# Will this change to a Trainium2 kernel pass its check?

The kernel runs 3 model parts in a row (aimv2, helium, llama1b) on the 8 cores of one Trainium2 chip. It is written with Tile and Bass and kept as a source tree under src/, which a build step joins into one file. The check builds it, runs it in the instruction-level simulator with the race detector on, and compares the outputs with a reference. The source before the change passes.

## The change

~~~diff
--- a/src/common/arena.py
+++ b/src/common/arena.py
@@ -20,7 +20,7 @@
     rows=(0, 1, 2, 3), q=4, k=5, v=6, table=7,
     scores=(0, 1, 2, 3), weights=(4, 7), mix=(5, 6), project=(7, 1, 2, 3),
     gate=(4, 4, 6, 4), up=(5, 5, 7, 5), hidden=(0, 1), down=((6, 7), (2, 3), (2, 3), (2, 3)),
-    fold=(2, 6, 2, 0), out=(2, 3, 3, 3),
+    fold=(2, 6, 2, 2), out=(2, 3, 3, 3),
 )
 HELIUM = SimpleNamespace(
     norm=(1, 0), raw=(6, 6, 4), swapped=(7, 7, 5), scores=((6, 7), (6, 7), (4, 5)), weights=(0, 1), project=(2, 6, 7),
--- a/src/schedule.py
+++ b/src/schedule.py
@@ -73,8 +73,8 @@
         (gains.turn, 4, 2), (weights, a, 0), (warm, 6, 1), (copy, a, 0, act), (warm, 4, 3),
         (project, a, 1), (send_x1, a, 1), gain(dve, a.wg, range(3)), (mix, a, 0),
         (project, a, 2), (send_x1, a, 2), (send_mix, a, 0), gain(dve, a.wg, range(3, 8)), gain(act, a.wu, range(2)),
-        (project, a, 3), (send_x1, a, 3), gain(dve, a.wu, range(4, 8)), gain(act, a.wu, range(2, 4)), (warm, 4, 6),
-        (sq, a, 1, dve), (h_loads.load_front, b, [a.x1R[1]]),
+        (project, a, 3), (send_x1, a, 3), (h_loads.load_front, b, [a.x1s[3]]), (l_loads.load_cache, c, "k", [0], [a.x1s[3]]), gain(dve, a.wu, range(4, 8)), gain(act, a.wu, range(2, 4)), (warm, 4, 6),
+        (sq, a, 1, dve),
         (up, a, 1, 0), (sums, a, 1), (roots, a, 1), (up, a, 1, 1), (activate, a, 1),
         (up, a, 2, 0), (sq, a, 2, dve), (turn, a, 1), (h_weights.twice, b), (sums, a, 2), (roots, a, 2), (warm, 2, 1),
         (down, a, 1, dve, act), (send_down, a, 1),
@@ -91,7 +91,7 @@
     swap, values, table, rotate, own = h_qkv.swap, h_qkv.values, h_norm.table, h_qkv.rotate, h_project.own_columns
     mix = lambda t: [(h_att.mix, b, t, 0), (h_att.mix, b, t, 1), (h_att.send, b, t)]
     return [
-        (sq, a, b, 0, act), (h_loads.load_back, b, [a.zR[0]]), (l_loads.load_queries, c, [a.zR[0]]), (l_loads.load_cache, c, "k", [0], [a.zR[0]]),
+        (sq, a, b, 0, act), (h_loads.load_back, b, [a.zR[0]]), (l_loads.load_queries, c, [a.zR[0]]),
         (products, a, b, 0, 0), (sums, b, 0), (roots, b, 0), (products, a, b, 0, 1), (rounded, b, 0), (values, b, 0), (swap, b, 0), (table, b, 0),
         (turn, a, 3), (rotate, b, 0), (own, a, b, 0), (warm, 4, 3),
         (scores, b, 0, 0), (scores, b, 0, 1), (exponents, b, 0, 0), (exponents, b, 0, 1), (fold, a, 2), (send_z, a, 2), (warm, 4, 3), (divide, b, 0, 0), (weights, b, 0, 0, dve), (warm, 4, 1),
@@ -100,18 +100,18 @@
         (up, a, 0, 1), (a_up.activate, a, 0), keys[1], (a_fold.rows, a, 1), (turn, a, 0), (warm, 3, 1),
         (h_project.run, b, 0), (l_loads.load_front, c, [b.mixR[0]]), (l_loads.load_cache, c, "k", [1], [b.mixR[0]]),
         (sq, a, b, 1, dve), (l_enter.pick, b, c), (l_enter.send, c), (products, a, b, 1, 0), (sums, b, 1), (roots, b, 1), (products, a, b, 1, 1),
-        (rounded, b, 1), (values, b, 1), (swap, b, 1), (table, b, 1), (rotate, b, 1), (own, a, b, 1), (fold, a, 3), (send_z, a, 3), keys[2],
-        (scores, b, 1, 0), (scores, b, 1, 1),
+        (rounded, b, 1), (values, b, 1), (swap, b, 1), (table, b, 1), (rotate, b, 1), (own, a, b, 1), (fold, a, 3), (send_z, a, 3),
+        (scores, b, 1, 0), (scores, b, 1, 1), (a_fold.rows, a, 2), (a_fold.rows, a, 3),
         (l_enter.gain, c), (l_loads.load_cache, c, "v", [0, 1], [c.xR]), (l_loads.load_back, c, [c.xR]), (exponents, b, 1, 0), (exponents, b, 1, 1),
         (l_qkv.products, c, 0), (l_enter.sums, c), (l_enter.roots, c), (l_qkv.tables, c), (l_qkv.scale_tables, c), (divide, b, 1, 0), (divide, b, 1, 1),
-        (l_qkv.products, c, 1), (l_qkv.rotate, c), (weights, b, 1, 0, act), (weights, b, 1, 1, act), keys[3],
-        (l_scores.spread, c), *mix(1), (warm, 2, 1), (l_scores.scores, c), (sq, a, b, 2, dve),
+        (l_qkv.products, c, 1), (l_qkv.rotate, c), (weights, b, 1, 0, act), (weights, b, 1, 1, act), keys[2], keys[3],
+        (l_scores.spread, c), *mix(1), (outputs.send_first, a, b), (warm, 2, 1), (l_scores.scores, c), (sq, a, b, 2, dve),
         (l_scores.exponents, c), (products, a, b, 2, 0), (sums, b, 2), (roots, b, 2), (products, a, b, 2, 1), (l_scores.divide, c), (rounded, b, 2),
         (l_mix.turn, c), (table, b, 2), (swap, b, 2), (values, b, 2),
         (l_mix.values, c), (rotate, b, 2), (own, a, b, 2), (warm, 6, 2), (l_mix.lift, c), (l_mix.send, c),
         (scores, b, 2, 0), (scores, b, 2, 1), (exponents, b, 2, 0), (exponents, b, 2, 1), (down, a, 0, dve, act), (send_down, a, 0), (warm, 2, 2),
         (divide, b, 2, 0), (divide, b, 2, 1), (weights, b, 2, 0, dve), (weights, b, 2, 1, act), *mix(2),
-        (a_fold.rows, a, 2), (a_fold.rows, a, 3), (outputs.send_first, a, b), (outputs.store_first, a, b),
+        (outputs.store_first, a, b),
         (h_project.run, b, 1), (l_project.run, b, c), (fold, a, 0), (a_fold.rows, a, 0), (warm, 3, 2), (h_project.run, b, 2),
         (outputs.send_last, a, b, c), (outputs.store_last, a, b, c),
     ]
~~~

## Review

The diff changes the fold entry of a slot table in src/common/arena.py and moves loads, keys, rows and send_first in src/schedule.py. First hunk: what do the fold numbers mean, and which other entries of that table name the same slots?

~~~text
$ cat -n src/common/arena.py | sed -n '1,60p'
1	from types import SimpleNamespace
2	from src.common.types import BF16, F32, P
3	SLAB = 207 * 1024
4	BANKS = 8
5	K = 1024
6	ENTRY, ENTRY_KEYS, ENTRY_END = 0, 16 * K, 24 * K
7	WEIGHTS1, WEIGHTS1_END = 24 * K, 49 * K
8	WORK1, WORK1_END = 49 * K, 88 * K
9	SOFTMAX1 = WORK1
10	HEADS1 = WORK1 + 8 * K
11	HIDDEN1, HIDDEN1_END = WORK1 + 12 * K, WORK1 + 12 * K + 7040
12	DOWN1 = WORK1_END - 11 * K
13	WEIGHTS2, WEIGHTS2_END = 88 * K, 112 * K
14	TWIN2, TWIN2_END = WEIGHTS2 + 8 * K, WEIGHTS2 + 16 * K
15	WORK2, WORK2_END = 112 * K, 132 * K
16	CONSTS, CONSTS_END = 132 * K, 136 * K
17	RECEIVE, RECEIVE_END = 136 * K, 206 * K
18	assert RECEIVE_END <= SLAB
19	AIMV2 = SimpleNamespace(
20	    rows=(0, 1, 2, 3), q=4, k=5, v=6, table=7,
21	    scores=(0, 1, 2, 3), weights=(4, 7), mix=(5, 6), project=(7, 1, 2, 3),
22	    gate=(4, 4, 6, 4), up=(5, 5, 7, 5), hidden=(0, 1), down=((6, 7), (2, 3), (2, 3), (2, 3)),
23	    fold=(2, 6, 2, 0), out=(2, 3, 3, 3),
24	)
25	HELIUM = SimpleNamespace(
26	    norm=(1, 0), raw=(6, 6, 4), swapped=(7, 7, 5), scores=((6, 7), (6, 7), (4, 5)), weights=(0, 1), project=(2, 6, 7),
27	)
28	LLAMA1B = SimpleNamespace(chain=3, qkv=2, past=2, values=2, keys=(6, 7, 4, 5))
29	class Arena:
30	    def __init__(self, nc, stack):
31	        self.nc = nc
32	        self.slab = stack.enter_context(nc.sbuf_tensor("slab", [P, SLAB // 2], BF16))
33	        self.base = nc.sbuf_base - SLAB
34	        self.bank = [stack.enter_context(nc.psum_tensor(f"bank{i}", [P, 512], F32)) for i in range(BANKS)]
35	        self.used = {}
36	    def place(self, name, shape, dtype, at, end=SLAB):
37	        size = 2 if dtype == BF16 else 4
38	        for n in shape[1:]:
39	            size *= n
40	        assert at % 64 == 0 and at + size <= end, (name, at, size, end)
41	        tensor = self.nc.alloc_sbuf_tensor_at(name, list(shape), dtype, offset=self.base + at)
42	        self.used[name] = (at, at + size)
43	        return tensor, -(-(at + size) // 64) * 64
44	    def lay(self, places, at, end, prefix=""):
45	        out = {}
46	        for name, (shape, dtype) in places.items():
47	            out[name], at = self.place(prefix + name, shape, dtype, at, end)
48	        return out, at
49	def wide(bank):
50	    return bank.bitcast(BF16)
~~~

The numbers are PSUM banks: fold[3] moves from bank 0 to bank 2, which lines 23 to 28 also give to fold[0], fold[2], out[0], HELIUM.project[0], LLAMA1B.qkv, past and values. Hazards so far: bank 2 shared while live, loads moved earlier, keys and send_first reordered. What does src/schedule.py, the other file of the diff, order around these steps?

~~~text
$ cat -n src/schedule.py | sed -n '50,125p'
50	        (gains.turn, 7, 1), CUT,
51	        (turn, a, 1), (copy, a, 1, dve), (squares, a, 1), (turn, a, 2), (copy, a, 2, dve), (squares, a, 2),
52	        (turn, a, 3), (copy, a, 3, dve), (squares, a, 3), (warm, 7, 1), (a_norm.roots, a),
53	        (a_loads.load_own, a),
54	        (consts.rest,), (h_weights.constants, b), CUT,
55	    ]
56	def aimv2(k, a, b, c):
57	    act, dve = k.act, k.dve
58	    scores, exponents, weights, copy, mix, send_mix = a_att.scores, a_att.exponents, a_att.weights, a_att.copy, a_att.mix, a_att.send
59	    project, send_x1 = a_project.run, a_project.send
60	    gain = lambda lane, w, tiles: (a_up.gains, a, lane, w, tiles)
61	    scale = lambda lane, half, tiles: (h_weights.scale, b, lane, half, tiles)
62	    sq, up, sums, roots = a_up.squares, a_up.products, a_up.sums, a_up.roots
63	    activate, turn, down, send_down = a_up.activate, a_up.turn, a_down.run, a_down.send
64	    queries, keys, values = a_qkv.copy_queries, a_qkv.copy_keys, a_qkv.copy_values
65	    return [
66	        (a_qkv.gains_qk, a), (a_qkv.gains_v, a), (a_norm.diagonals, a), (a_qkv.products_qk, a),
67	        (a_qkv.products_v, a, range(6)), (queries, a, 1, 1), (keys, a), (queries, a, 2, 2),
68	        (scores, a, 1), (a_qkv.products_v, a, (6, 7)), (scores, a, 2), (scores, a, 3), (exponents, a, 1), (values, a),
69	        (queries, a, 0, 1), (scores, a, 0), (exponents, a, 2),
70	        (warm, 4, 2), (weights, a, 1), (exponents, a, 3), (warm, 5, 2), (copy, a, 1, dve), (mix, a, 1), (send_mix, a, 1),
71	        (weights, a, 2), (warm, 6, 1), (copy, a, 2, act), (exponents, a, 0), (mix, a, 2), (send_mix, a, 2),
72	        (weights, a, 3), (warm, 5, 2), (copy, a, 3, dve), (mix, a, 3), (send_mix, a, 3),
73	        (gains.turn, 4, 2), (weights, a, 0), (warm, 6, 1), (copy, a, 0, act), (warm, 4, 3),
74	        (project, a, 1), (send_x1, a, 1), gain(dve, a.wg, range(3)), (mix, a, 0),
75	        (project, a, 2), (send_x1, a, 2), (send_mix, a, 0), gain(dve, a.wg, range(3, 8)), gain(act, a.wu, range(2)),
76	        (project, a, 3), (send_x1, a, 3), gain(dve, a.wu, range(4, 8)), gain(act, a.wu, range(2, 4)), (warm, 4, 6),
77	        (sq, a, 1, dve), (h_loads.load_front, b, [a.x1R[1]]),
78	        (up, a, 1, 0), (sums, a, 1), (roots, a, 1), (up, a, 1, 1), (activate, a, 1),
79	        (up, a, 2, 0), (sq, a, 2, dve), (turn, a, 1), (h_weights.twice, b), (sums, a, 2), (roots, a, 2), (warm, 2, 1),
80	        (down, a, 1, dve, act), (send_down, a, 1),
81	        (up, a, 2, 1), scale(dve, 0, range(8)), (activate, a, 2), (sq, a, 3, act), (up, a, 3, 0), scale(act, 1, (0,)),
82	        (sums, a, 3), (roots, a, 3), (turn, a, 2), (project, a, 0), scale(dve, 1, (5, 6, 7)), (warm, 2, 2),
83	        (a_fold.run, a, 1), (a_fold.send, a, 1), (send_x1, a, 0), scale(act, 1, (1, 2, 3)), (down, a, 2, act, act), (send_down, a, 2), scale(act, 1, (4,)),
84	        (h_weights.add_up, b, (0, 1, 2, 3, 5, 6, 7, 4)), (up, a, 3, 1), (h_weights.angles, b, (7, 6)), (activate, a, 3), (warm, 7, 3),
85	    ]
86	def helium(k, a, b, c):
87	    act, dve = k.act, k.dve
88	    scores, exponents, divide, weights, keys = h_att.scores, h_att.exponents, h_att.divide, h_att.weights, l_cache.steps(k, c)
89	    up, turn, down, send_down, fold, send_z = a_up.products, a_up.turn, a_down.run, a_down.send, a_fold.run, a_fold.send
90	    sq, products, sums, roots, rounded = h_norm.squares, h_qkv.products, h_norm.sums, h_norm.roots, h_qkv.rounded
91	    swap, values, table, rotate, own = h_qkv.swap, h_qkv.values, h_norm.table, h_qkv.rotate, h_project.own_columns
92	    mix = lambda t: [(h_att.mix, b, t, 0), (h_att.mix, b, t, 1), (h_att.send, b, t)]
93	    return [
94	        (sq, a, b, 0, act), (h_loads.load_back, b, [a.zR[0]]), (l_loads.load_queries, c, [a.zR[0]]), (l_loads.load_cache, c, "k", [0], [a.zR[0]]),
95	        (products, a, b, 0, 0), (sums, b, 0), (roots, b, 0), (products, a, b, 0, 1), (rounded, b, 0), (values, b, 0), (swap, b, 0), (table, b, 0),
96	        (turn, a, 3), (rotate, b, 0), (own, a, b, 0), (warm, 4, 3),
97	        (scores, b, 0, 0), (scores, b, 0, 1), (exponents, b, 0, 0), (exponents, b, 0, 1), (fold, a, 2), (send_z, a, 2), (warm, 4, 3), (divide, b, 0, 0), (weights, b, 0, 0, dve), (warm, 4, 1),
98	        (divide, b, 0, 1), (weights, b, 0, 1, dve), (warm, 4, 1), *mix(0),
99	        (down, a, 3, dve, act), (send_down, a, 3), (a_up.squares, a, 0, act), (up, a, 0, 0), keys[0], (a_up.sums, a, 0), (a_up.roots, a, 0),
100	        (up, a, 0, 1), (a_up.activate, a, 0), keys[1], (a_fold.rows, a, 1), (turn, a, 0), (warm, 3, 1),
101	        (h_project.run, b, 0), (l_loads.load_front, c, [b.mixR[0]]), (l_loads.load_cache, c, "k", [1], [b.mixR[0]]),
102	        (sq, a, b, 1, dve), (l_enter.pick, b, c), (l_enter.send, c), (products, a, b, 1, 0), (sums, b, 1), (roots, b, 1), (products, a, b, 1, 1),
103	        (rounded, b, 1), (values, b, 1), (swap, b, 1), (table, b, 1), (rotate, b, 1), (own, a, b, 1), (fold, a, 3), (send_z, a, 3), keys[2],
104	        (scores, b, 1, 0), (scores, b, 1, 1),
105	        (l_enter.gain, c), (l_loads.load_cache, c, "v", [0, 1], [c.xR]), (l_loads.load_back, c, [c.xR]), (exponents, b, 1, 0), (exponents, b, 1, 1),
106	        (l_qkv.products, c, 0), (l_enter.sums, c), (l_enter.roots, c), (l_qkv.tables, c), (l_qkv.scale_tables, c), (divide, b, 1, 0), (divide, b, 1, 1),
107	        (l_qkv.products, c, 1), (l_qkv.rotate, c), (weights, b, 1, 0, act), (weights, b, 1, 1, act), keys[3],
108	        (l_scores.spread, c), *mix(1), (warm, 2, 1), (l_scores.scores, c), (sq, a, b, 2, dve),
109	        (l_scores.exponents, c), (products, a, b, 2, 0), (sums, b, 2), (roots, b, 2), (products, a, b, 2, 1), (l_scores.divide, c), (rounded, b, 2),
110	        (l_mix.turn, c), (table, b, 2), (swap, b, 2), (values, b, 2),
111	        (l_mix.values, c), (rotate, b, 2), (own, a, b, 2), (warm, 6, 2), (l_mix.lift, c), (l_mix.send, c),
112	        (scores, b, 2, 0), (scores, b, 2, 1), (exponents, b, 2, 0), (exponents, b, 2, 1), (down, a, 0, dve, act), (send_down, a, 0), (warm, 2, 2),
113	        (divide, b, 2, 0), (divide, b, 2, 1), (weights, b, 2, 0, dve), (weights, b, 2, 1, act), *mix(2),
114	        (a_fold.rows, a, 2), (a_fold.rows, a, 3), (outputs.send_first, a, b), (outputs.store_first, a, b),
115	        (h_project.run, b, 1), (l_project.run, b, c), (fold, a, 0), (a_fold.rows, a, 0), (warm, 3, 2), (h_project.run, b, 2),
116	        (outputs.send_last, a, b, c), (outputs.store_last, a, b, c),
117	    ]
~~~

The diff guards load_front by a.x1s[3] in place of a.x1R[1] (line 77 of this listing), and load_cache k [0] by a.x1s[3] in place of a.zR[0] (line 94); line 103 places fold 3 between own 1 and send_z. From these names: where are x1s, x1R, zR, load_front, load_cache and send_first defined and used?

~~~text
$ grep -rnE 'x1s\b|x1R\b|def load_|def send_first|def store_first|\.fold\b|zR\b|zs\b|AIMV2\.fold' src
src/aimv2/project.py:13:    k.dve.add(nc.vector.tensor_copy(p.x1s[t][:], out))
src/aimv2/project.py:14:    k.dve.over(p.x1s[t])
src/aimv2/project.py:18:    k.exchange.gather(p.x1R[t][:], p.x1s[t][:], "R p c -> S p R c")
src/aimv2/plan.py:36:    **per(TILES, "x1s", [P, P], BF16),
src/aimv2/plan.py:53:    **per(TILES, "x1R", [P, CORES, P], BF16),
src/aimv2/plan.py:55:    **per(TILES - 1, "zR", [P, CORES, P], BF16),
src/aimv2/fold.py:5:    nc, number, bank = k.nc, AIMV2.fold[t], k.bank[AIMV2.fold[t]]
src/aimv2/fold.py:15:    k.exchange.gather(p.zR[t - 1][:], p.ys[t][:], "R p c -> S p R c")
src/aimv2/mlp_up.py:16:    p.at["squared", t] = norms.square(k, lane, p.sq[t][:], p.x1R[t][:])
src/aimv2/mlp_up.py:17:    lane.over(p.x1R[t], p.sq[t])
src/aimv2/mlp_up.py:26:        nc.tensor.matmul(gate[:, 0:HIDDEN], p.x1R[t][:, j, :], p.wg[:, j, :], **one)
src/aimv2/mlp_up.py:27:        inst = nc.tensor.matmul(up[:, 0:HIDDEN], p.x1R[t][:, j, :], p.wu[:, j, :], **one)
src/aimv2/mlp_up.py:29:    k.pe.over(p.x1R[t], p.wg, p.wu, gate, up)
src/aimv2/loads.py:4:def load_entry(k, p):
src/aimv2/loads.py:12:def load_index(k):
src/aimv2/loads.py:15:def load_own(k, p):
src/aimv2/loads.py:18:def load_mlp(k, p):
src/outputs.py:10:def send_first(k, a, b):
src/outputs.py:12:def store_first(k, a, b):
src/outputs.py:20:    early = a.mixR + a.x1R + a.dnR + a.zR + a.yN[1:] + b.mixR + b.yN[:1] + [c.xR, c.mixR, *c.kc, c.vc, c.wo, c.wq, c.wkv, b.wo]
src/schedule.py:77:        (sq, a, 1, dve), (h_loads.load_front, b, [a.x1R[1]]),
src/schedule.py:94:        (sq, a, b, 0, act), (h_loads.load_back, b, [a.zR[0]]), (l_loads.load_queries, c, [a.zR[0]]), (l_loads.load_cache, c, "k", [0], [a.zR[0]]),
src/common/gains.py:15:def load_entry(k):
src/common/gains.py:17:def load_third(k):
src/llama1b/loads.py:4:def load_cache(k, c, which, halves, after):
src/llama1b/loads.py:11:def load_queries(k, c, after):
src/llama1b/loads.py:13:def load_front(k, c, after):
src/llama1b/loads.py:19:def load_back(k, c, after):
src/helium/config.py:12:    return a.zR[t], a.zR[t][:]
src/helium/project.py:6:    b.at["owned", t] = k.pool.add(k.nc.gpsimd.tensor_copy(b.zown[t][:], a.zR[t][:, ds(k.own_slot, 2), :]))
src/helium/project.py:7:    k.pool.over(b.zown[t], a.zR[t])
src/helium/loads.py:11:def load_angles(k, b):
src/helium/loads.py:14:def load_queries(k, b):
src/helium/loads.py:16:def load_front(k, b, after):
src/helium/loads.py:19:def load_back(k, b, after):
~~~

The grep showed x1s written by dve in src/aimv2/project.py:13 and gathered at line 18, fold's bank read in src/aimv2/fold.py:5, and x1s, x1R and zR declared in src/aimv2/plan.py:36-55. From that plan: which bytes hold these tiles, and what else shares the bytes that the earlier loads may overwrite?

~~~text
$ cat -n src/aimv2/plan.py | sed -n '1,80p'
1	from src.aimv2.config import HIDDEN, KT, PARTS, STEP, TILES, TOKENS
2	from src.common import arena
3	from src.common.places import Places, per
4	from src.common.types import BF16, CORES, F32, P
5	ENTRY = {
6	    **per(TILES, "x", [P, KT * P], BF16),
7	    **per(2, "junk", [P, KT * P], BF16),
8	    "diag": ([P, 2, TILES, P], BF16),
9	    "table": ([P, TOKENS], F32),
10	}
11	TURNED = {"hT": ([P, KT, TOKENS], BF16)}
12	SQUARES = per(TILES, "sq", [P, KT, P], BF16)
13	WEIGHTS = {
14	    **per(PARTS, "w1", [P, 2, STEP, P], BF16),
15	    "w1v": ([P, KT, P], BF16),
16	    "wo": ([P, KT, P], BF16),
17	    "wg": ([P, KT, HIDDEN], BF16),
18	    "wu": ([P, KT, HIDDEN], BF16),
19	    "wd": ([P, 3, KT * P], BF16),
20	}
21	SOFTMAX = {**per(TILES, "P", [P, TOKENS], BF16), **per(TILES, "PT", [P, TILES, P], BF16)}
22	HEADS = {
23	    "qT": ([P, TOKENS], BF16),
24	    "kT": ([P, TOKENS], BF16),
25	    "v": ([P, TILES, P], BF16),
26	}
27	ROWS = {
28	    **per(2, "tanh", [P, HIDDEN], F32),
29	    **per(2, "gate", [P, HIDDEN], F32),
30	    **per(2, "hid", [P, HIDDEN], BF16),
31	}
32	WORK = {
33	    "xs": ([P, TILES, P], BF16),
34	    **per(TILES, "mixs", [P, P], BF16),
35	    **per(TILES, "x1f", [P, P], F32),
36	    **per(TILES, "x1s", [P, P], BF16),
37	    **per(TILES, "ys", [P, P], BF16),
38	    **per(TILES, "yn", [P, P], BF16),
39	    "ssq": ([P, TILES], F32),
40	    "r": ([P, TILES], F32),
41	    "high": ([P, TILES], BF16),
42	    "low": ([P, TILES], F32),
43	    **per(TILES, "nmax", [P, 1], F32),
44	    **per(TILES, "rsum", [P, 1], F32),
45	    **per(TILES, "rinv", [P, 1], F32),
46	    **per(TILES, "mean", [P, 1], F32),
47	    **per(TILES, "rh", [P, 1], F32),
48	    **per(TILES, "c", [P, 1], F32),
49	}
50	DOWN = {**per(TILES, "dns", [P, KT, P], BF16), **per(TILES, "hidT", [P, 3, P], BF16)}
51	RECEIVE = {
52	    **per(TILES, "mixR", [P, CORES, P], BF16),
53	    **per(TILES, "x1R", [P, CORES, P], BF16),
54	    **per(TILES, "dnR", [P, CORES, P], BF16),
55	    **per(TILES - 1, "zR", [P, CORES, P], BF16),
56	    **per(TILES, "yN", [P, CORES, P], BF16),
57	}
58	class Plan(Places):
59	    def __init__(self, arena_):
60	        super().__init__(arena_, "a_")
61	        self.at = {}
62	        self.lay(ENTRY, arena.ENTRY, arena.ENTRY_KEYS)
63	        self.lay(TURNED, arena.ENTRY_KEYS, arena.ENTRY_END)
64	        self.lay(SQUARES, arena.ENTRY_KEYS, arena.ENTRY_END)
65	        self.lay(WEIGHTS, arena.WEIGHTS1, arena.WEIGHTS1_END)
66	        self.lay(SOFTMAX, arena.SOFTMAX1, arena.HEADS1)
67	        self.lay(HEADS, arena.HEADS1, arena.HIDDEN1)
68	        self.lay(ROWS, arena.HIDDEN1, arena.HIDDEN1_END)
69	        self.lay(WORK, arena.HIDDEN1_END, arena.DOWN1)
70	        self.lay(DOWN, arena.DOWN1, arena.WORK1_END)
71	        self.receive_end = self.receive(RECEIVE, arena.RECEIVE, arena.RECEIVE_END)
~~~

The plan lays x, junk, diag and table at 0 to 16 K, hT and sq at 16 K to 24 K, and receive tiles from 136 K. Where does the llama1b plan place the target of the moved load_cache: which bytes does kc take?

~~~text
$ grep -rnE 'self\.lay\(|receive\(|"kc|per\([0-9A-Z]+, "kc|dma_start|k\.(load|exchange|sync|lane)\w*\.?\w*\(|DMA|queue|lib/concourse/none|\.bring\(|\.fetch\(' src
src/aimv2/project.py:18:    k.exchange.gather(p.x1R[t][:], p.x1s[t][:], "R p c -> S p R c")
src/aimv2/plan.py:62:        self.lay(ENTRY, arena.ENTRY, arena.ENTRY_KEYS)
src/aimv2/plan.py:63:        self.lay(TURNED, arena.ENTRY_KEYS, arena.ENTRY_END)
src/aimv2/plan.py:64:        self.lay(SQUARES, arena.ENTRY_KEYS, arena.ENTRY_END)
src/aimv2/plan.py:65:        self.lay(WEIGHTS, arena.WEIGHTS1, arena.WEIGHTS1_END)
src/aimv2/plan.py:66:        self.lay(SOFTMAX, arena.SOFTMAX1, arena.HEADS1)
src/aimv2/plan.py:67:        self.lay(HEADS, arena.HEADS1, arena.HIDDEN1)
src/aimv2/plan.py:68:        self.lay(ROWS, arena.HIDDEN1, arena.HIDDEN1_END)
src/aimv2/plan.py:69:        self.lay(WORK, arena.HIDDEN1_END, arena.DOWN1)
src/aimv2/plan.py:70:        self.lay(DOWN, arena.DOWN1, arena.WORK1_END)
src/aimv2/plan.py:71:        self.receive_end = self.receive(RECEIVE, arena.RECEIVE, arena.RECEIVE_END)
src/aimv2/fold.py:15:    k.exchange.gather(p.zR[t - 1][:], p.ys[t][:], "R p c -> S p R c")
src/aimv2/attention.py:30:    k.exchange.gather(p.mixR[t][:], p.mixs[t][:], "R p c -> S p R c")
src/aimv2/mlp_down.py:23:    k.exchange.scatter(p.dnR[t][:], p.dns[t][:], "R p S c -> S p R c")
src/aimv2/loads.py:10:    k.stream.load("load_gains", [gains.load_entry(k), *gains.loads(k, k.gains.first, gains.FIRST)], queue="scalar")
src/aimv2/loads.py:17:    k.nc.gpsimd.dma_start(p.xs[:], own)
src/outputs.py:11:    k.exchange.collect([rows(a, 1), rows(a, 2), rows(a, 3), block(b, 0)])
src/outputs.py:13:    k.exchange.store([y0(k, a, 1), y0(k, a, 2), y0(k, a, 3), y1(k, b, 0)])
src/outputs.py:15:    k.exchange.gather(c.yN[:], c.ys[:], "R b c -> S b R c")
src/outputs.py:16:    k.exchange.collect([rows(a, 0), block(b, 1), block(b, 2)])
src/outputs.py:17:    k.exchange.close()
src/outputs.py:22:    k.exchange.store([y0(k, a, 0), y1(k, b, 1), (k.outs[2][:, :], c.yN[:]), y1(k, b, 2)])
src/common/stream.py:9:    def load(self, name, loads, queue="sync", after=()):
src/common/stream.py:10:        done, count, engine, window = {}, {}, getattr(self.nc, queue), WINDOW
src/common/stream.py:23:                engine.dma_start(dst, src).then_inc(self.ring[i], 16)
src/common/places.py:14:    def receive(self, places, at, end):
src/common/places.py:16:        at = self.lay(places, at, end)
src/common/exchange.py:44:                    self.tc.nc.sync.dma_start(dst, src)
src/llama1b/mix.py:58:    k.exchange.gather(c.mixR[:], c.mixs[:], "R p h b -> S p R h b")
src/llama1b/plan.py:6:    **per(2, "kc", [P, SEQS // 2, TILES, HEAD], BF16),
src/llama1b/plan.py:46:        self.lay(CACHE, arena.ENTRY, arena.ENTRY_END)
src/llama1b/plan.py:47:        self.lay(FRONT_A, arena.TWIN2, arena.TWIN2_END)
src/llama1b/plan.py:48:        self.lay(SPREAD, self.lay(FRONT_B, arena.WEIGHTS1, arena.WEIGHTS1 + 4 * arena.K), arena.WEIGHTS1 + 6 * arena.K)
src/llama1b/plan.py:49:        self.lay(BACK, arena.RECEIVE, arena.RECEIVE + 8 * arena.K)
src/llama1b/plan.py:50:        self.lay(EARLY, work_at, arena.WORK2_END)
src/llama1b/plan.py:52:        self.lay(TURN_A, rows, rows + 1408)
src/llama1b/plan.py:53:        self.lay(TURN_B, rows + 2 * 1408, rows + 3 * 1408)
src/llama1b/plan.py:54:        self.lay(TURNED, rows + 4 * 1408, rows + 4 * 1408 + 704)
src/llama1b/plan.py:55:        self.lay(TAIL, self.receive(RECEIVE, receive_at, arena.RECEIVE_END), arena.SLAB)
src/llama1b/enter.py:19:    k.exchange.gather(c.xR[:], c.xs[:], "R p j c -> S p R j c")
(47 lines in all)
~~~

The earlier grep pointed to src/llama1b/loads.py:4 for load_cache, whose guard the diff replaces with a.x1s[3]. How does it use its after list, which tiles does it write, and on which lane?

~~~text
$ cat -n src/llama1b/loads.py | sed -n '1,30p'
1	from src.common.stream import pieces
2	from src.common.types import P
3	from src.llama1b.config import SEQS
4	def load_cache(k, c, which, halves, after):
5	    src = k.ins[{"k": "llama1b_k_past", "v": "llama1b_v_past"}[which]][:, 0, :, :].rearrange("b (p t) e -> p b t e", p=P)
6	    n = SEQS // 2
7	    both = [(c.kc[i], c.kc[i][:], src[:, i * n : (i + 1) * n]) for i in range(2)] if which == "k" else pieces(c.vc, c.vc[:], src, n)
8	    k.stream.load("load_cache", [both[i] for i in halves], after=after)
9	def pairs(ap):
10	    return ap.rearrange("(r p j) c -> p r (j c)", p=P, j=2)
11	def load_queries(k, c, after):
12	    k.stream.load("load_llama1b", [(c.wq, c.wq[:].rearrange("p (r j) c -> p r (j c)", j=2), pairs(k.ins["llama1b_w_q"][:, :]))], after=after)
13	def load_front(k, c, after):
14	    ins = k.ins
15	    loads = [(c.wkv, c.wkv[:, :, i, :, :].rearrange("p r j c -> p r (j c)"), pairs(ins[f"llama1b_w_{name}"][:, :])) for i, name in enumerate("kv")]
16	    for raw, name in ((c.cosn, "cos"), (c.sinn, "sin")):
17	        loads.append((raw, raw[:], ins[f"llama1b_{name}"][0:1, :].to_broadcast([SEQS, 32])))
18	    k.stream.load("load_llama1b", loads, after=after)
19	def load_back(k, c, after):
20	    src = k.ins["llama1b_w_o"][:, :].rearrange("(k p) c -> p k c", p=P)
21	    k.stream.load("load_llama1b_o", pieces(c.wo, c.wo[:], src, 8), after=after)
~~~

load_cache writes c.kc[i] from DRAM through k.stream.load with after (lines 4 to 8), and CACHE is laid at ENTRY, byte 0 (llama1b/plan.py:46). The queue argument is left out, and src/common/stream.py:9 has sync as default. How does that load use after, WINDOW and the ring, and what can block it?

~~~text
$ cat -n src/common/stream.py | sed -n '1,45p'
1	RING = 12
2	WINDOW = 0
3	class Stream:
4	    def __init__(self, tc):
5	        self.tc, self.nc = tc, tc.nc
6	        self.ring = [tc.alloc_semaphore(f"load{i}") for i in range(RING)]
7	        self.total = [0] * RING
8	        self.next = 0
9	    def load(self, name, loads, queue="sync", after=()):
10	        done, count, engine, window = {}, {}, getattr(self.nc, queue), WINDOW
11	        with self.tc.tile_critical(name=name, done=done):
12	            if after:
13	                engine.keepalive_nop([engine.lower_ap(t[:]) for t in after])
14	                done[self.ring[self.next % RING], 16] = [t[:] for t in after]
15	            listed = {(self.next + j) % RING for j in range(len(loads))}
16	            for tensor, dst, src in loads:
17	                i, behind = self.next % RING, (self.next - window) % RING
18	                if window:
19	                    engine.wait_ge(self.ring[behind], count.get(behind, 0 if behind in listed else self.total[behind]))
20	                self.next += 1
21	                count[i] = count.get(i, 0) + 16
22	                self.total[i] += 16
23	                engine.dma_start(dst, src).then_inc(self.ring[i], 16)
24	                done.setdefault((self.ring[i], count[i]), []).append(tensor[:])
25	def pieces(tensor, dst, src, step):
26	    n = dst.shape[1]
27	    return [(tensor, dst[:, i : min(i + step, n)], src[:, i : min(i + step, n)]) for i in range(0, n, step)]
~~~

Lines 12 to 14 put one keepalive nop that reads the after tiles on sync, and lines 19 to 24 add 16 per DMA to a ring of 12 semaphores, skipping the wait of line 19, as WINDOW is 0. The placement grep showed src/common/exchange.py:44 also issues on sync. What order do gather, scatter, collect and store impose on engines and bytes?

~~~text
$ cat -n src/common/exchange.py | sed -n '1,62p'
1	from contextlib import contextmanager
2	from concourse import mybir
3	from concourse.libnrt import ArmIdentity
4	from concourse.replica_groups import get_dma_mask_from_physical
5	from src.common.types import CORES, EVERYONE
6	NODE = 128
7	class Exchange:
8	    def __init__(self, tc, handle):
9	        self.tc, self.cc = tc, handle
10	        self.free = list(handle.sems)
11	        self.sent, self.count, self.sources = self.free.pop(0), 0, []
12	        self.where = {arm.logical: arm.pa for arm in (ArmIdentity(i, n=NODE) for i in range(NODE))}
13	        masks = [get_dma_mask_from_physical(self.where[r].phys, self.where[0].phys) for r in range(CORES)]
14	        self.arrivals = sum(bin(mask).count("1") for mask in masks)
15	    def broadcast(self, received, sent, **pattern):
16	        sem = self.free.pop(0)
17	        inc = self.cc.remote_dma_broadcast_einops(received, sent, remote_sem=sem, local_sem=self.sent, **pattern)
18	        self.count += self.tc.nc.gpsimd.remote_dma_broadcast_local_sem_inc
19	        self.sources.append(sent)
20	        self.cc.wait_inc(sem, inc, acquire=[received])
21	    def gather(self, received, sent, pattern):
22	        self.broadcast(received, sent, repeat=pattern)
23	    def scatter(self, received, sent, pattern):
24	        self.broadcast(received, sent, rearrange=pattern)
25	    def close(self):
26	        self.cc.wait_inc(self.sent, self.count, acquire_for_writing=self.sources, block_collective=True)
27	    def arms(self, engine):
28	        for arm in self.tc.SwitchCoreId([engine], n=NODE):
29	            rank = arm.logical % CORES
30	            yield arm, rank, self.where[arm.logical - rank]
31	    def collect(self, moves):
32	        sems = [self.free.pop(0) for _ in moves]
33	        for arm, rank, root in self.arms(mybir.EngineType.Pool):
34	            mask = get_dma_mask_from_physical(arm.pa.phys, root.phys)
35	            for sem, (_, slot, sent) in zip(sems, moves):
36	                self.cc.remote_dma(slot(rank), sent, remote_sem=sem, pid=root.pnc, routing_id=root.rid, dma_engine_mask=mask)
37	            if rank == 0:
38	                for sem, (buffer, _, _) in zip(sems, moves):
39	                    self.cc.wait_inc(sem, self.arrivals, acquire=[buffer[:]])
40	    def store(self, pairs):
41	        for _, rank, _ in self.arms(mybir.EngineType.SP):
42	            if rank == 0:
43	                for dst, src in pairs:
44	                    self.tc.nc.sync.dma_start(dst, src)
45	@contextmanager
46	def opened(tc, buffers, count):
47	    with tc.collective(replica_groups=EVERYONE, shared_outs=[b[:] for b in buffers], sems=count) as handle:
48	        yield Exchange(tc, handle)
~~~

Lines 31 to 39 give each move of collect its own popped semaphore, and in the arm of rank 0 call wait_inc for the arrivals on it. The load grep pointed to src/helium/loads.py:16 and the placement grep to llama1b/plan.py:46. What size and place does kc have?

~~~text
$ grep -rnE '^(SEQS|TILES|HEAD|KT|PARTS|STEP|TOKENS|HIDDEN|CACHE|WEIGHTS|FRONT|TWIN)\b.*=|"(vc|kc|wqkv|wq|wkv|wo|twin)":|arena\.(WEIGHTS2|TWIN2|WORK2|ENTRY|WEIGHTS1|CONSTS)\b.*\)|stream\.load\(|^    (b|loads|src) = .*|, after=after' src
src/aimv2/config.py:1:TOKENS, WIDTH, HEAD, HIDDEN = 512, 1024, 128, 352
src/aimv2/config.py:2:TILES = TOKENS // 128
src/aimv2/config.py:4:KT = WIDTH // 128
src/aimv2/config.py:5:PARTS, STEP = 2, 4
src/aimv2/plan.py:13:WEIGHTS = {
src/aimv2/plan.py:16:    "wo": ([P, KT, P], BF16),
src/aimv2/plan.py:62:        self.lay(ENTRY, arena.ENTRY, arena.ENTRY_KEYS)
src/aimv2/plan.py:65:        self.lay(WEIGHTS, arena.WEIGHTS1, arena.WEIGHTS1_END)
src/aimv2/loads.py:10:    k.stream.load("load_gains", [gains.load_entry(k), *gains.loads(k, k.gains.first, gains.FIRST)], queue="scalar")
src/aimv2/loads.py:11:    k.stream.load("load_entry", rows + weights)
src/aimv2/loads.py:20:    k.stream.load("load_mlp", [
src/common/gains.py:8:PARTS, STEP, PAIRS = 2, 4, 8
src/common/consts.py:22:        self.tensors, self.end = arena_.lay(PLACES, arena.CONSTS, arena.CONSTS_END)
src/common/consts.py:48:    src = c.ones[:, 0:16].rearrange("p (s i q) -> p s i q", s=2, i=2)
src/llama1b/mix.py:39:    src = mix[:, 0 : QUARTERS * HEAD].rearrange("p (g e) -> p g e", g=QUARTERS)
src/llama1b/config.py:1:SEQS, WIDTH, HEAD, HEADS, PAST = 16, 2048, 64, 4, 512
src/llama1b/config.py:2:KT = 16
src/llama1b/config.py:3:TILES = PAST // 128
src/llama1b/plan.py:5:CACHE = {
src/llama1b/plan.py:8:    "vc": ([P, SEQS, TILES, HEAD], BF16),
src/llama1b/plan.py:10:FRONT_A = {"wq": ([P, KT, HEADS * HEAD], BF16)}
src/llama1b/plan.py:11:FRONT_B = {"wkv": ([P, CORES, 2, 2, HEAD], BF16)}
src/llama1b/plan.py:12:BACK = {"wo": ([P, KT, OUT], BF16)}
src/llama1b/plan.py:46:        self.lay(CACHE, arena.ENTRY, arena.ENTRY_END)
src/llama1b/plan.py:47:        self.lay(FRONT_A, arena.TWIN2, arena.TWIN2_END)
src/llama1b/plan.py:48:        self.lay(SPREAD, self.lay(FRONT_B, arena.WEIGHTS1, arena.WEIGHTS1 + 4 * arena.K), arena.WEIGHTS1 + 6 * arena.K)
src/llama1b/loads.py:5:    src = k.ins[{"k": "llama1b_k_past", "v": "llama1b_v_past"}[which]][:, 0, :, :].rearrange("b (p t) e -> p b t e", p=P)
src/llama1b/loads.py:8:    k.stream.load("load_cache", [both[i] for i in halves], after=after)
src/llama1b/loads.py:12:    k.stream.load("load_llama1b", [(c.wq, c.wq[:].rearrange("p (r j) c -> p r (j c)", j=2), pairs(k.ins["llama1b_w_q"][:, :]))], after=after)
src/llama1b/loads.py:15:    loads = [(c.wkv, c.wkv[:, :, i, :, :].rearrange("p r j c -> p r (j c)"), pairs(ins[f"llama1b_w_{name}"][:, :])) for i, name in enumerate("kv")]
src/llama1b/loads.py:18:    k.stream.load("load_llama1b", loads, after=after)
src/llama1b/loads.py:20:    src = k.ins["llama1b_w_o"][:, :].rearrange("(k p) c -> p k c", p=P)
src/llama1b/loads.py:21:    k.stream.load("load_llama1b_o", pieces(c.wo, c.wo[:], src, 8), after=after)
src/helium/config.py:1:TOKENS, HEAD, HEADS = 384, 128, 2
src/helium/config.py:2:TILES = TOKENS // 128
src/helium/config.py:3:KT = 8
src/helium/plan.py:5:WEIGHTS = {
src/helium/plan.py:6:    "wqkv": ([P, KT, COLUMNS], BF16),
src/helium/plan.py:8:    "wo": ([P, OUT_KT, OUT], BF16),
src/helium/plan.py:44:        self.lay(WEIGHTS, arena.WEIGHTS2, arena.WEIGHTS2_END)
(49 lines in all)
~~~

kc[0] is 8 x 4 x 64 x 2 = 4096 bytes at byte 0, so it covers x[0] and x[1] of 2048 bytes each. Open is the load ring: kc[0], load_back and load_queries change slots, while x1s[3] may not imply that older loads ended. src/aimv2/loads.py:10-20 was named by the grep: how many DMAs come before, in which slots?

~~~text
$ cat -n src/aimv2/loads.py | sed -n '1,40p'
1	from src.aimv2.config import PARTS, STEP, TILES
2	from src.common import gains
3	from src.common.types import P, ds
4	def load_entry(k, p):
5	    ins, x = k.ins, k.ins["aimv2_x"]
6	    rows = [(p.x[t], p.x[t][:], x[t * P : (t + 1) * P, :]) for t in range(TILES)]
7	    source = lambda name, a: ins[name][512 * a : 512 * a + 512, :].rearrange("(p b) c -> p b c", b=STEP)
8	    weights = [(p.w1[a], p.w1[a][:, i, :, :], source(f"aimv2_w_{name}", a)) for a in range(PARTS) for i, name in enumerate("qk")]
9	    weights += [(p.w1v, p.w1v[:, STEP * a : STEP * (a + 1), :], source("aimv2_w_v", a)) for a in range(PARTS)]
10	    k.stream.load("load_gains", [gains.load_entry(k), *gains.loads(k, k.gains.first, gains.FIRST)], queue="scalar")
11	    k.stream.load("load_entry", rows + weights)
12	def load_index(k):
13	    k.pid = k.nc.gpsimd.partition_id()
14	    k.own_slot = (k.pid % 4) * 2
15	def load_own(k, p):
16	    own = k.ins["aimv2_x"][:, ds(k.pid * P, P)].rearrange("(t p) c -> p t c", p=P)
17	    k.nc.gpsimd.dma_start(p.xs[:], own)
18	def load_mlp(k, p):
19	    ins, down = k.ins, k.ins["aimv2_w_down"]
20	    k.stream.load("load_mlp", [
21	        (p.wo, p.wo[:], ins["aimv2_w_o"][:, :].rearrange("(k p) c -> p k c", p=P)),
22	        (p.wg, p.wg[:], ins["aimv2_w_gate"][:, :].rearrange("(k p) c -> p k c", p=P)),
23	        (p.wu, p.wu[:], ins["aimv2_w_up"][:, :].rearrange("(k p) c -> p k c", p=P)),
24	        *gains.loads(k, k.gains.second, gains.SECOND), gains.load_third(k),
25	        (p.wd, p.wd[:, 0:2, :], down[0 : 2 * P, :].rearrange("(k p) c -> p k c", p=P)),
26	        (p.wd, p.wd[0:96, 2, :], down[2 * P :, :]),
27	    ])
~~~

src/helium/loads.py:16 holds load_front, and lines 11, 14 and 19 hold the other helium loads, named by the earlier grep. How many DMAs does each add to the ring, and which tensors do they write?

~~~text
$ cat -n src/helium/loads.py | sed -n '1,30p'
1	from src.common.stream import pieces
2	from src.common.types import P
3	from src.helium.config import HEADS
4	def rows(k, b, half):
5	    w, first = ((b.wqkv, 0), (b.wtwin, 1024))[half]
6	    loads = []
7	    for c, n, name in ((0, HEADS * P, "q"), (HEADS * P, P, "k"), (HEADS * P + P, P, "v")):
8	        src = k.ins[f"helium_w_{name}"][first : first + 1024, :].rearrange("(k p) c -> p k c", p=P)
9	        loads.append((w, w[:, :, c : c + n], src))
10	    return loads
11	def load_angles(k, b):
12	    loads = [(raw, raw[:], k.ins[name][:, :].rearrange("(t p) c -> p t c", p=P)) for raw, name in ((b.cosn, "helium_cos"), (b.sinn, "helium_sin"))]
13	    k.stream.load("load_angles", loads)
14	def load_queries(k, b):
15	    k.stream.load("load_helium_q", rows(k, b, 0)[:1])
16	def load_front(k, b, after):
17	    low, high = rows(k, b, 0), rows(k, b, 1)
18	    k.stream.load("load_helium", [low[1], low[2], high[0], high[1], high[2]], after=after)
19	def load_back(k, b, after):
20	    src = k.ins["helium_w_o"][:, :].rearrange("(k p) c -> p k c", p=P)
21	    k.stream.load("load_helium_o", pieces(b.wo, b.wo[:], src, 8), after=after)
~~~

load_front adds 5 DMAs and load_cache k [0] adds 1; load_mlp adds wo, wg, wu, the second gains, one third and two of wd (lines 20 to 27), load_angles 2 and load_queries 1. Ring slots depend on their order and gains.SECOND. Which order and counts do src/schedule.py and gains show?

~~~text
$ grep -rnE '^(FIRST|SECOND|THIRD|FIRST, SECOND).*=|def loads|def (add|over)\b|tile_(release|over|free|critical)|loads\.load_(entry|mlp|angles|queries)|load_third|return \[\(|add_release|release|self\.(last|pending|open|done|inst|held)\b|AIMV2\.fold|def rows|p\.yn\[|number' src
src/aimv2/norm.py:44:def table(k, p, number):
src/aimv2/norm.py:45:    bank = k.bank[number]
src/aimv2/norm.py:46:    k.take(k.pe, number)
src/aimv2/norm.py:53:    p.at["tabled"] = k.give(k.act.add(k.nc.scalar.copy(p.table[:], bank[:, 0:TOKENS])), number)
src/aimv2/project.py:6:    nc, number, bank = k.nc, AIMV2.project[t], k.bank[AIMV2.project[t]]
src/aimv2/project.py:8:    k.take(k.pe, number)
src/aimv2/project.py:15:    k.give(k.dve.add(nc.vector.tensor_copy(p.x1f[t][:], out)), number)
src/aimv2/fold.py:5:    nc, number, bank = k.nc, AIMV2.fold[t], k.bank[AIMV2.fold[t]]
src/aimv2/fold.py:7:    k.take(k.pe, number)
src/aimv2/fold.py:12:    k.give(n, number)
src/aimv2/fold.py:16:def rows(k, p, t):
src/aimv2/fold.py:17:    nc, number, bank = k.nc, AIMV2.out[t], k.bank[AIMV2.out[t]]
src/aimv2/fold.py:19:    k.take(k.pe, number)
src/aimv2/fold.py:24:    k.give(k.act.add(nc.scalar.copy(p.yn[t][:], out)), number)
src/aimv2/fold.py:25:    k.act.over(bank, p.yn[t])
src/aimv2/attention.py:13:    number = AIMV2.scores[t]
src/aimv2/attention.py:14:    p.at["powered", t] = attention.exponents(k, number, TOKENS, p.nmax[t], p.P[t], p.rsum[t], p.at["scored", t])
src/aimv2/attention.py:16:    number = AIMV2.weights[turn_of(t) % 2]
src/aimv2/attention.py:18:    p.at["turned", t] = attention.turn(k, number, TOKENS, p.P[t], divided)
src/aimv2/attention.py:20:    number = AIMV2.weights[turn_of(t) % 2]
src/aimv2/attention.py:21:    p.at["copied", t] = attention.copy(k, number, TOKENS, p.PT[t], p.at["turned", t], lane)
src/aimv2/attention.py:23:    number = AIMV2.mix[turn_of(t) % 2]
src/aimv2/attention.py:24:    bank = k.bank[number]
src/aimv2/attention.py:25:    n = attention.mix(k, number, TOKENS, p.v, p.PT[t], p.at["copied", t], p.at["v"])
src/aimv2/attention.py:27:    k.give(k.act.add(k.nc.scalar.copy(p.mixs[t][:], bank[:, 0:P])), number)
src/aimv2/loads.py:24:        *gains.loads(k, k.gains.second, gains.SECOND), gains.load_third(k),
src/outputs.py:2:def rows(a, t):
src/schedule.py:46:        (a_loads.load_entry, a),
src/schedule.py:48:        (a_loads.load_index,), (a_loads.load_mlp, a), (h_loads.load_angles, b), (h_loads.load_queries, b),
src/schedule.py:94:        (sq, a, b, 0, act), (h_loads.load_back, b, [a.zR[0]]), (l_loads.load_queries, c, [a.zR[0]]), (l_loads.load_cache, c, "k", [0], [a.zR[0]]),
src/common/warm.py:1:def warm(k, number, n):
src/common/warm.py:2:    nc, bank, zeros = k.nc, k.bank[number], k.consts.blank
src/common/warm.py:3:    k.wait_for(k.pe, number, "blank")
src/common/gains.py:5:FIRST = (("aimv2_g_m", 8),)
src/common/gains.py:6:SECOND = (("helium_g_a", 16),)
src/common/gains.py:7:THIRD = "llama1b_g_a"
src/common/gains.py:17:def load_third(k):
src/common/gains.py:19:def loads(k, raw, inputs):
src/common/gains.py:25:def turn(k, number, which):
src/common/gains.py:26:    nc, bank, columns, ident = k.nc, k.bank[number], getattr(k.consts, f"gains{which}"), k.consts.ident
(116 lines in all)
~~~

The grep gave order and counts: load_entry, load_mlp, load_angles and load_queries at schedule lines 46 and 48, and one entry in SECOND. It showed take and give around fold and rows, and over as a call at src/aimv2/fold.py:25, but not its definition. Still open: the bodies of take, give and over.

## Verdict

1. The change moves fold[3] from bank 0 to 2, load_front and kc[0] behind x1s[3], keys[2] behind the helium weights, and rows 2, 3 and send_first forward.
2. kc[0] is 4096 bytes at byte 0, over x[0] and x[1] (aimv2/plan.py:5-12). zR[0] guarded it; now x1s[3] does. The schedule puts project 3 after norm, attention and mix, so their readers have likely ended; the sq tiles start at 16 K and are clear.
3. Load ring: load_gains 2 (one entry plus one of FIRST, likely), load_entry 4+4+2=10, load_mlp 3+1+1+2=7, angles 2, queries 1, total 22. load_front takes 22 to 26 as before; kc[0] takes 27, slot 3, after helium_g_a at 15, likely read by gains.turn 2 (schedule line 73) ahead of project 3. load_front's 26 follows wu at 14; no read line proves wu ended under either guard, so this stays open.
4. Bank 2: fold calls take and give (fold.py:7, 12); helium project 0 precedes it in the list, llama1b products follow. The bodies of take and give were not read, so this is open and weighed likely safe.
5. send_first: rows 1 to 3 and project 0 now stand before it; collect pops separate semaphores (exchange.py:32), and the sends whose arrivals rank 0 awaits with wait_inc have inputs that come earlier in the list. A cycle is unlikely.
6. The greatest risk is step 3; it likely comes out clean.

Forecast: passes.

## The check

~~~text
tile_stack_aimv2_helium_llama1b.py: 45 modules, 1645 lines
Relative error of output 0 in the simulator: 3.684e-03
Relative error of output 1 in the simulator: 6.046e-03
Relative error of output 2 in the simulator: 7.651e-03
1 passed
~~~

## What the pass rests on

The kernel passed with all three outputs compared, which does not show why. Left open were the bodies of take and give, which fold calls for its bank. src/common/core.py is likely their home, by the k.take calls in src/aimv2/fold.py:7 and the folder of stream.py. What do they wait on?

~~~text
$ cat -n src/common/core.py | sed -n '1,60p'
1	from src.common.arena import Arena
2	from src.common.consts import Consts
3	from src.common.lanes import Lanes
4	from src.common.stream import Stream
5	class Core(Lanes):
6	    def __init__(self, tc, ins, outs, stack):
7	        super().__init__(tc)
8	        self.nc, self.ins, self.outs = tc.nc, ins, outs
9	        self.arena = Arena(tc.nc, stack)
10	        self.bank = self.arena.bank
11	        self.consts = Consts(self.arena, self.touched)
12	        self.stream = Stream(tc)
13	        self.exchange = None
14	        self.held, self.busy = {}, set()
15	    def take(self, lane, *names):
16	        self.wait_for(lane, *names)
17	        for name in names:
18	            if isinstance(name, int):
19	                assert name not in self.busy, f"bank {name} is still in use"
20	                self.busy.add(name)
21	    def wait_for(self, lane, *names):
22	        assert not self.busy & set(names), f"of banks {names} one is still in use"
23	        lane.wait(*(self.held.get(name) for name in names))
24	    def give(self, mark, *names):
25	        for name in names:
26	            self.held[name] = mark
27	            self.busy.discard(name)
28	        return mark
~~~

src/aimv2/fold.py:5-25 was pointed to by the grep for AIMV2.fold. Which instructions of fold and rows write and read the bank, and which waits stand before the first write?

~~~text
$ cat -n src/aimv2/fold.py | sed -n '1,30p'
1	from src.common import matmul
2	from src.common.arena import AIMV2, wide
3	from src.common.types import ALU, CORES, P
4	def run(k, p, t):
5	    nc, number, bank = k.nc, AIMV2.fold[t], k.bank[AIMV2.fold[t]]
6	    out = bank[:, 0:P]
7	    k.take(k.pe, number)
8	    n = k.pe.add(matmul.accumulate(nc, out, [(k.consts.ident[:], p.dnR[t][:, r, :]) for r in range(CORES)]))
9	    k.pe.over(p.dnR[t])
10	    k.dve.wait(n)
11	    p.at["folded", t] = n = k.dve.add(nc.vector.tensor_tensor(p.ys[t][:], out, p.x1f[t][:], ALU.add))
12	    k.give(n, number)
13	    k.dve.over(bank, p.x1f[t], p.ys[t])
14	def send(k, p, t):
15	    k.exchange.gather(p.zR[t - 1][:], p.ys[t][:], "R p c -> S p R c")
16	def rows(k, p, t):
17	    nc, number, bank = k.nc, AIMV2.out[t], k.bank[AIMV2.out[t]]
18	    out = wide(bank)[:, 0:P]
19	    k.take(k.pe, number)
20	    k.pe.wait(p.at["folded", t])
21	    n = k.pe.add(nc.tensor.transpose(out, p.ys[t][:], k.consts.ident[:]))
22	    k.pe.over(p.ys[t])
23	    k.act.wait(n)
24	    k.give(k.act.add(nc.scalar.copy(p.yn[t][:], out)), number)
25	    k.act.over(bank, p.yn[t])
~~~

core.py:15-28 shows take asserting that no one still holds a bank and handing the mark held for it to lane.wait. Core extends Lanes, imported from src/common/lanes.py. Where do over, touched and wait stand there?

~~~text
$ grep -rnE 'def (over|wait|add|touched|lay|receive|flush|open|start|begin|emit|__init__)|touched|tile_critical|release|done=|tile_from|acquire|semaphore|wait_ge|then_inc' src/common
src/common/arena.py:30:    def __init__(self, nc, stack):
src/common/arena.py:44:    def lay(self, places, at, end, prefix=""):
src/common/gains.py:10:    def __init__(self, arena_, at, end):
src/common/core.py:6:    def __init__(self, tc, ins, outs, stack):
src/common/core.py:11:        self.consts = Consts(self.arena, self.touched)
src/common/core.py:21:    def wait_for(self, lane, *names):
src/common/stream.py:4:    def __init__(self, tc):
src/common/stream.py:6:        self.ring = [tc.alloc_semaphore(f"load{i}") for i in range(RING)]
src/common/stream.py:11:        with self.tc.tile_critical(name=name, done=done):
src/common/stream.py:19:                    engine.wait_ge(self.ring[behind], count.get(behind, 0 if behind in listed else self.total[behind]))
src/common/stream.py:23:                engine.dma_start(dst, src).then_inc(self.ring[i], 16)
src/common/lanes.py:15:    def __init__(self, tc, engine, name):
src/common/lanes.py:16:        self.engine, self.sem = engine, tc.alloc_semaphore(name)
src/common/lanes.py:18:    def begin(self, section, done):
src/common/lanes.py:20:    def add(self, inst):
src/common/lanes.py:21:        inst.then_inc(self.sem, 1)
src/common/lanes.py:24:    def wait(self, *marks):
src/common/lanes.py:30:            self.engine.wait_ge(m.lane.sem, m.n)
src/common/lanes.py:31:    def over(self, *tensors):
src/common/lanes.py:34:    def __init__(self, tc):
src/common/lanes.py:37:        self.touched = {}
src/common/lanes.py:46:        self.touched.clear()
src/common/lanes.py:50:        with self.tc.tile_critical(name=name, done=done):
src/common/lanes.py:54:                    lane.over(*self.touched.values())
src/common/consts.py:21:    def __init__(self, arena_, touched):
src/common/consts.py:23:        self.touched = touched
src/common/consts.py:26:        self.touched[name] = tensor
src/common/places.py:4:    def __init__(self, arena_, prefix):
src/common/places.py:6:    def lay(self, places, at, end):
src/common/places.py:14:    def receive(self, places, at, end):
src/common/exchange.py:8:    def __init__(self, tc, handle):
src/common/exchange.py:20:        self.cc.wait_inc(sem, inc, acquire=[received])
src/common/exchange.py:26:        self.cc.wait_inc(self.sent, self.count, acquire_for_writing=self.sources, block_collective=True)
src/common/exchange.py:39:                    self.cc.wait_inc(sem, self.arrivals, acquire=[buffer[:]])
src/common/exchange.py:46:def opened(tc, buffers, count):
src/common/play.py:5:    def flush():
src/common/norms.py:7:def add_eps(engine, out, mean, eps):
~~~

How does a lane turn add, wait and over into semaphores, and does over end a tile so that another tile at its bytes may be written?

~~~text
$ cat -n src/common/lanes.py | sed -n '1,80p'
1	from contextlib import contextmanager
2	from dataclasses import dataclass
3	@dataclass(frozen=True)
4	class Mark:
5	    lane: "Lane"
6	    section: int
7	    n: int
8	def flat(marks):
9	    for m in marks:
10	        if isinstance(m, tuple):
11	            yield from flat(m)
12	        elif m is not None:
13	            yield m
14	class Lane:
15	    def __init__(self, tc, engine, name):
16	        self.engine, self.sem = engine, tc.alloc_semaphore(name)
17	        self.n, self.section, self.done = 0, 0, None
18	    def begin(self, section, done):
19	        self.n, self.section, self.done = 0, section, done
20	    def add(self, inst):
21	        inst.then_inc(self.sem, 1)
22	        self.n += 1
23	        return Mark(self, self.section, self.n)
24	    def wait(self, *marks):
25	        last = {}
26	        for m in flat(marks):
27	            if m.section == self.section and m.n > last.get(m.lane.sem.num, m).n - 1:
28	                last[m.lane.sem.num] = m
29	        for m in last.values():
30	            self.engine.wait_ge(m.lane.sem, m.n)
31	    def over(self, *tensors):
32	        self.done.setdefault((self.sem, self.n), []).extend(t[:] for t in tensors)
33	class Lanes:
34	    def __init__(self, tc):
35	        nc = tc.nc
36	        self.tc, self.sections = tc, 0
37	        self.touched = {}
38	        self.pe = Lane(tc, nc.tensor, "pe")
39	        self.act = Lane(tc, nc.scalar, "act")
40	        self.dve = Lane(tc, nc.vector, "dve")
41	        self.pool = Lane(tc, nc.gpsimd, "pool")
42	        self.all = (self.pe, self.act, self.dve, self.pool)
43	    @contextmanager
44	    def section(self, name):
45	        self.sections += 1
46	        self.touched.clear()
47	        done = {}
48	        for lane in self.all:
49	            lane.begin(self.sections, done)
50	        with self.tc.tile_critical(name=name, done=done):
51	            yield
52	            for lane in self.all:
53	                if lane.n:
54	                    lane.over(*self.touched.values())
~~~

lanes.py:31-54 shows over only noting done marks for tile_critical; whether kc[0] also waits for x by address was not shown, so that guard's weight stays open. The moved send_first needs yn[2] and yn[3] from rows (fold.py:24). Which tiles does src/outputs.py:2-13 send, and does anything there wait for rows?

~~~text
$ cat -n src/outputs.py | sed -n '1,24p'
1	from src.common.types import P
2	def rows(a, t):
3	    return a.yN[t], lambda r: a.yN[t][:, r, :], a.yn[t][:]
4	def block(b, t):
5	    return b.yN[t], lambda r: b.yN[t][:, r, :], b.ys[t][:]
6	def y0(k, a, t):
7	    return k.outs[0][t * P : (t + 1) * P, :].rearrange("p (r c) -> p r c", c=P), a.yN[t][:]
8	def y1(k, b, t):
9	    return k.outs[1][t * P : (t + 1) * P, :], b.yN[t][:]
10	def send_first(k, a, b):
11	    k.exchange.collect([rows(a, 1), rows(a, 2), rows(a, 3), block(b, 0)])
12	def store_first(k, a, b):
13	    k.exchange.store([y0(k, a, 1), y0(k, a, 2), y0(k, a, 3), y1(k, b, 0)])
14	def send_last(k, a, b, c):
15	    k.exchange.gather(c.yN[:], c.ys[:], "R b c -> S b R c")
16	    k.exchange.collect([rows(a, 0), block(b, 1), block(b, 2)])
17	    k.exchange.close()
18	def store_last(k, a, b, c):
19	    sp = k.nc.sync
20	    early = a.mixR + a.x1R + a.dnR + a.zR + a.yN[1:] + b.mixR + b.yN[:1] + [c.xR, c.mixR, *c.kc, c.vc, c.wo, c.wq, c.wkv, b.wo]
21	    sp.keepalive_nop([sp.lower_ap(t[:]) for t in early])
22	    k.exchange.store([y0(k, a, 0), y1(k, b, 1), (k.outs[2][:, :], c.yN[:]), y1(k, b, 2)])
~~~

outputs.py:3, 5 and 11 show that send_first reads a.yn[1], a.yn[2], a.yn[3] and b.ys[0], and its lines name no mark of rows. fold.py:24 fills yn, and the change moved rows 2 and 3 up to line 104 ahead of send_first. Does the kernel fail when rows 3 alone moves behind send_first?

The early send_first rests on the order in the list of src/schedule.py: rows 2 and rows 3 stand at line 104, ahead of send_first at line 108. rows 3 is what copies the last tile into a.yn[3] (fold.py:24), and collect reads that tile for its third move (outputs.py:3 and 11). With rows 3 back in its old place, the list asks for the send of a.yn[3] before its writer. The remote DMA should then read bytes that nothing has written through yn[3].

~~~diff
--- a/src/schedule.py
+++ b/src/schedule.py
@@ -101,7 +101,7 @@
         (h_project.run, b, 0), (l_loads.load_front, c, [b.mixR[0]]), (l_loads.load_cache, c, "k", [1], [b.mixR[0]]),
         (sq, a, b, 1, dve), (l_enter.pick, b, c), (l_enter.send, c), (products, a, b, 1, 0), (sums, b, 1), (roots, b, 1), (products, a, b, 1, 1),
         (rounded, b, 1), (values, b, 1), (swap, b, 1), (table, b, 1), (rotate, b, 1), (own, a, b, 1), (fold, a, 3), (send_z, a, 3),
-        (scores, b, 1, 0), (scores, b, 1, 1), (a_fold.rows, a, 2), (a_fold.rows, a, 3),
+        (scores, b, 1, 0), (scores, b, 1, 1), (a_fold.rows, a, 2),
         (l_enter.gain, c), (l_loads.load_cache, c, "v", [0, 1], [c.xR]), (l_loads.load_back, c, [c.xR]), (exponents, b, 1, 0), (exponents, b, 1, 1),
         (l_qkv.products, c, 0), (l_enter.sums, c), (l_enter.roots, c), (l_qkv.tables, c), (l_qkv.scale_tables, c), (divide, b, 1, 0), (divide, b, 1, 1),
         (l_qkv.products, c, 1), (l_qkv.rotate, c), (weights, b, 1, 0, act), (weights, b, 1, 1, act), keys[2], keys[3],
@@ -111,7 +111,7 @@
         (l_mix.values, c), (rotate, b, 2), (own, a, b, 2), (warm, 6, 2), (l_mix.lift, c), (l_mix.send, c),
         (scores, b, 2, 0), (scores, b, 2, 1), (exponents, b, 2, 0), (exponents, b, 2, 1), (down, a, 0, dve, act), (send_down, a, 0), (warm, 2, 2),
         (divide, b, 2, 0), (divide, b, 2, 1), (weights, b, 2, 0, dve), (weights, b, 2, 1, act), *mix(2),
-        (outputs.store_first, a, b),
+        (a_fold.rows, a, 3), (outputs.store_first, a, b),
         (h_project.run, b, 1), (l_project.run, b, c), (fold, a, 0), (a_fold.rows, a, 0), (warm, 3, 2), (h_project.run, b, 2),
         (outputs.send_last, a, b, c), (outputs.store_last, a, b, c),
     ]
~~~

Bad read: the run likely stops at the remote DMA of send_first, src/common/exchange.py:36, with an uninitialized read of a_yn3, and no output is compared.

~~~text
tile_stack_aimv2_helium_llama1b.py: 45 modules, 1645 lines
E   concourse.bass_interp.WorkerFailure: Worker process crashed during simulation: 1 (exit code 1), 2 (exit code 1), 3 (exit code 1), 4 (exit code 1), 5 (exit code 1), 6 (exit code 1), 7 (exit code 1), 8 (exit code 1)
E   Worker 1 raised RuntimeError: Attempt to read data for sbuf tensor timed_kernel/a_yn3_164 (id: 77) accessed memory that's uninitialized [len(self.mem_ids) = 246]
E   caused by RuntimeError: in instruction I-1994: OpDebugInfo(OpDebugInfoData { op_name: None, tensorizer_id: None, filename: Some("tile_stack_aimv2_helium_llama1b.py"), lineno: Some(891), bass_funcname: Some("common_exchange__Exchange.collect"), kernel_name: Some("test_tile_stack_aimv2_helium_llama1b:timed_kernel"), 
E   (The other workers' errors are in this exception's `raised`, and on stderr.)
1 failed
~~~

## Why

In src/schedule.py the change moves send_first up behind mix(1), and moves rows 2 and rows 3 up ahead of it. The rows step copies into a.yn[t] (src/aimv2/fold.py:24), and collect sends a.yn[1] to a.yn[3] and b.ys[0] (src/outputs.py:3, 5 and 11). With rows 3 alone moved behind send_first, the run failed in Exchange.collect: worker 1 read a_yn3 uninitialized. That run bears out this order alone. The runs do not isolate the x1s[3] guard of load_front and kc[0], the load ring, the later keys[2], or fold[3] in bank 2. In these runs, the kernel failed with rows 3 listed behind send_first and passed with rows 1 to 3 listed ahead of it, before and after the change.

Read before the verdict: src/common/arena.py:1-60, src/schedule.py:50-125, src/aimv2/plan.py:1-80, src/llama1b/loads.py:1-30, src/common/stream.py:1-45, src/common/exchange.py:1-62, src/aimv2/loads.py:1-40, src/helium/loads.py:1-30.
